# Will this change to a Trainium2 kernel pass its check?

The kernel runs 3 model parts in a row (swinl, fnetl, tinyllama) on the 8 cores of one Trainium2 chip. It is written with Tile and Bass and kept as a source tree under src/, which a build step joins into one file. The check builds it, runs it in the instruction-level simulator with the race detector on, and compares the outputs with a reference. The source before the change passes.

## The change

~~~diff
--- a/src/common/vectors.py
+++ b/src/common/vectors.py
@@ -1,11 +1,9 @@
 from src.common import evac
 from src.common.kinds import BF16, P
-def width(kn, names):
-    return sum(kn.ins[n].shape[0] // P for n in names)
-def views(kn, cols, names):
+def views(kn, cols, names, size=None):
     at, out = 0, {}
     for n in names:
-        k = kn.ins[n].shape[0] // P
+        k = size or kn.ins[n].shape[0] // P
         out[n] = cols[:, at : at + k]
         at += k
     return out
@@ -22,12 +20,12 @@
         k = kn.ins[n].shape[0] // P
         queue.dma_start(out=tile[:, at : at + k], in_=kn.ins[n][:].rearrange("(p k) -> p k", k=k))
         at += k
-def blocks(kn, rows, cols, names, bank):
-    nc, n = kn.nc, width(kn, names)
+def blocks(kn, rows, cols, names, bank, size=None):
+    nc, n = kn.nc, sum(size or kn.ins[x].shape[0] // P for x in names)
     ps = kn.psum("vec_ps", [P, n], BF16, bank)
     nc.tensor.transpose(ps[:], rows[:n, :], kn["ident"][:n, :n])
     evac.copy(nc, "v", cols[:, :n], ps[:])
-    return views(kn, cols, names)
+    return views(kn, cols, names, size)
 def runs(kn, loaded, cols, names):
     kn.nc.vector.tensor_copy(cols[:], loaded[:])
     return views(kn, cols, names)
--- a/src/schedule.py
+++ b/src/schedule.py
@@ -32,18 +32,15 @@
     stream.issue(s_load.tokens(kn))
     s_load.small(kn)
     consts.make(kn)
-    s_load.bias_table(kn)
     warm.make(kn)
     warm.spin(kn, 10, 7)
     ex.open(PHASES[0])
-    stream.issue(s_load.half_weights(kn, ("w_k", "w_q"), 0))
+    stream.issue(s_load.head_weights(kn, ("w_q", "w_k")))
     swinl.begin(kn)
     warm.spin(kn, 4, 7)
     stream.issue(s_load.bias(kn, 0))
-    stream.issue(s_load.half_weights(kn, ("w_v",), 0))
-    stream.issue(s_load.half_weights(kn, ("w_k", "w_q"), 1))
+    stream.issue(s_load.head_weights(kn, ("w_v",)))
     stream.issue(s_load.bias(kn, 1))
-    stream.issue(s_load.half_weights(kn, ("w_v",), 1))
     stream.issue(s_load.bias(kn, 2))
     stream.issue(s_load.spread_tokens(kn))
     stream.issue(s_load.weights(kn, ("w_o", "w_up", "w_down")))
--- a/src/swinl/attention.py
+++ b/src/swinl/attention.py
@@ -1,21 +1,21 @@
 from src.common import evac
 from src.common.kinds import ACT, ALU, BF16, F32, P, X
-from src.swinl.config import DIM, WINDOW
+from src.swinl.config import DIM, ROUND, WINDOW
 from src.swinl.plan import E_RING, T_RING
 S_BANKS, T_BANKS, O_BANK = (0, 1, 2), (3, 4), 5
-def heads(u):
-    return 2 * (u // 4), u % 4
 class Attention:
     def __init__(self, kn):
         self.kn, self.s, self.e, self.tp, self.eT, self.o = kn, {}, {}, {}, {}, {}
         kn.new("mixT")
     def scores(self, u):
-        kn, nc, (m, r) = self.kn, self.kn.nc, heads(u)
+        kn, nc, m, r = self.kn, self.kn.nc, u // ROUND, u % ROUND
         s = self.s[u] = kn.psum("s", [P, 2, WINDOW], F32, S_BANKS[u % len(S_BANKS)])
-        nc.tensor.matmul(s[:], kn["mirror"][:], kn[f"pb{u // 4}"][:, u % 4].rearrange("p j i -> p i j"), start=True, stop=False)
-        rows = slice(32 * r, 32 * r + 32)
+        pb, rows = kn[f"pb{m}"], slice(32 * r, 32 * r + 32)
         for i in range(2):
-            nc.tensor.matmul(s[:, i, :], kn["qT"][rows, m + i, :], kn["kT"][rows, m + i, :], start=False, stop=i == 1)
+            nc.tensor.matmul(s[:, i, :], kn["mirror"][:], pb[:, r, i * P : i * P + WINDOW], start=i == 0, stop=False)
+        for i in range(2):
+            q = kn["qT"][rows, m, (1 - i) * P : (2 - i) * P]
+            nc.tensor.matmul(s[:, i, :], q, kn["kT"][rows, m, :], start=False, stop=i == 1)
     def soft(self, u):
         kn, nc, s = self.kn, self.kn.nc, self.s[u]
         top, e = kn.new(f"top{u % E_RING}"), kn.new(f"e{u % E_RING}")
@@ -33,25 +33,28 @@
         self.eT[u] = self.kn.new(f"eT{u % T_RING}")
         evac.copy(self.kn.nc, eng, self.eT[u][:], self.tp[u][:])
     def values(self, u):
-        kn, nc, (m, r) = self.kn, self.kn.nc, heads(u)
+        kn, nc, m, r = self.kn, self.kn.nc, u // ROUND, u % ROUND
         if r == 0:
-            self.o[u // 4] = kn.psum("o", [P, 8, DIM + 1], F32, O_BANK)
+            self.o[m] = kn.psum("o", [P, 2, ROUND, DIM + 1], F32, O_BANK)
         for i in range(2):
             for c in range(2):
-                nc.tensor.matmul(self.o[u // 4][:, 4 * i + r, :], self.eT[u][:, i, c, :], kn["v"][:, c, 4 * (m + i) + r, :], start=c == 0, stop=c == 1)
-    def finish(self, rnd):
-        kn, nc, o = self.kn, self.kn.nc, self.o[rnd]
-        inv, mix = kn.new(f"inv{rnd}"), kn.new(f"mix{rnd}")
-        nc.vector.reciprocal(inv[:], o[:, :, DIM])
+                nc.tensor.matmul(self.o[m][:, i, r, :], self.eT[u][:, i, c, :], kn["v"][:, c, u, :], start=c == 0, stop=c == 1)
+    def finish(self, m):
+        kn, nc, o = self.kn, self.kn.nc, self.o[m]
+        inv, mix = kn.new(f"inv{m}"), kn.new(f"mix{m}")
+        nc.vector.reciprocal(inv[:], o[:, :, :, DIM].rearrange("p i r -> p (i r)"))
         out = mix[:].rearrange("p (h d) -> p h d", d=DIM)
-        nc.vector.tensor_tensor(out, o[:, :, :DIM], inv[:].unsqueeze(2).broadcast_to([P, 8, DIM]), ALU.mult)
-        kn.ex.scatter_rows(f"spread{rnd}", mix[:])
-    def mix_turn(self, rnd, bank, engines):
+        src = o[:].rearrange("p i r d -> p (i r) d")[:, :, :DIM]
+        nc.vector.tensor_tensor(out, src, inv[:].unsqueeze(2).broadcast_to([P, 2 * ROUND, DIM]), ALU.mult)
+        kn.ex.scatter_rows(f"spread{m}", mix[:])
+    def mix_turn(self, m, bank, engines):
         kn, nc = self.kn, self.kn.nc
         ps = kn.psum("mixT_ps", [P, 2, P], F32, bank)
-        for i in range(2):
-            nc.tensor.matmul(ps[:, i, :], kn[f"spread{rnd}"][:, i * P : (i + 1) * P], kn["perm"][:], start=True, stop=True)
-        for i in range(2):
-            k = 2 * rnd + i
-            evac.add(nc, engines[i], kn["mixT"][:, k, :], ps[:, i, :], kn.s_cols2["swinl_b_v"][:, k : k + 1])
+        for half in range(2):
+            for i in range(2):
+                src = kn[f"spread{m}"][:, i * P : (i + 1) * P]
+                nc.tensor.matmul(ps[:, half, :], src, kn["perm_heads"][:, half, 1 - i, :], start=i == 0, stop=i == 1)
+        for half in range(2):
+            k = 3 * half + m
+            evac.add(nc, engines[half], kn["mixT"][:, k, :], ps[:, half, :], kn.s_cols2["swinl_b_v"][:, k : k + 1])
 
--- a/src/swinl/config.py
+++ b/src/swinl/config.py
@@ -1,10 +1,11 @@
 D = 768
 KT = 6
-HEADS = 24
+HEADS = 12
 DIM = 32
 WINDOW = 256
-UNITS = 12
-OWN = 128
+OWN = 384
+MT = 3
+ROUND = 4
 FF = 384
 FT = 3
 EPS = 1e-5
--- a/src/swinl/layer.py
+++ b/src/swinl/layer.py
@@ -2,19 +2,19 @@
 from src.common.kinds import F32, P
 from src.swinl import mlp, norms, order, proj, qkv, sums
 from src.swinl.attention import Attention
-from src.swinl.config import BLOCKS, BLOCKS2, FT, LATE, RUNS, RUNS2
+from src.swinl.config import BLOCKS, BLOCKS2, FT, LATE, MT, RUNS, RUNS2
 def begin(kn):
     norms.first_stats(kn)
     cols = vectors.runs(kn, kn["s_run"], kn.new("s_runs"), RUNS)
     norms.first_turn(kn, cols)
-    kn.s_cols = vectors.blocks(kn, kn["s_rows"], kn.new("s_cols"), BLOCKS, 7)
+    kn.s_cols = vectors.blocks(kn, kn["s_rows"], kn.new("s_cols"), BLOCKS, 7, MT)
     qkv.begin(kn)
 def second_vectors(kn):
     kn.s_cols2 = vectors.blocks(kn, kn["s_rows2"], kn.new("s_cols2"), BLOCKS2, 7)
     kn.s_runs2 = vectors.runs(kn, kn["s_run2"], kn.new("s_runs2"), RUNS2)
 def attention(kn):
     at = Attention(kn)
-    order.run(kn, at, kn.s_cols, lambda: second_vectors(kn))
+    order.run(kn, at, lambda: second_vectors(kn))
     proj.begin(kn)
     warm.spin(kn, 4, 3)
     at.mix_turn(2, 2, "vs")
--- a/src/swinl/load.py
+++ b/src/swinl/load.py
@@ -1,7 +1,7 @@
 import concourse.bass as bass
 from src.common import vectors
-from src.common.kinds import BF16, CORES, P
-from src.swinl.config import BIAS_ROW, BIAS_SPAN, BIAS_ZERO, BLOCKS, BLOCKS2, HALVES, OWN, RUNS, RUNS2, SH, UNITS, WINDOW
+from src.common.kinds import CORES, P
+from src.swinl.config import BIAS_ROW, BIAS_SPAN, BIAS_ZERO, BLOCKS, BLOCKS2, HEADS, MT, OWN, ROUND, RUNS, RUNS2, SH, WINDOW
 def blocks(src):
     return src[:, :].rearrange("(k p) n -> p k n", p=P)
 def runs(src):
@@ -15,34 +15,25 @@
     x = kn.new("x_mine")
     return [(x, [(x[r * SH : (r + 1) * SH, :], kn.ins["swinl_x"][bass.ds(kn.pid * SH + r * P, SH), :]) for r in range(CORES)])]
 def small(kn):
-    first = BIAS_ZERO - (P - 1) - kn.half * OWN
-    table = kn.new("table")
-    for a in range(3):
-        for i in range(2):
-            src = bass.AP(kn.ins["swinl_pos_bias"], first + (8 * a + 4 * i) * BIAS_ROW, [[BIAS_ROW, 4], [1, BIAS_SPAN]])
-            kn.nc.scalar.dma_start(out=table[4 * a : 4 * a + 4, i, :], in_=src)
-    vectors.load_runs(kn, kn.nc.sync, kn.new("s_run"), RUNS)
-    vectors.load_blocks(kn, kn.nc.sync, kn.new("s_rows"), BLOCKS)
+    q, rows = kn.nc.scalar, kn.new("s_rows")
+    vectors.load_runs(kn, q, kn.new("s_run"), RUNS)
+    for i, n in enumerate(BLOCKS):
+        q.dma_start(out=rows[i * MT : (i + 1) * MT, :], in_=kn.ins[n][:].rearrange("(k p) -> k p", p=P)[bass.ds(kn.half * MT, MT), :])
 def late_small(kn):
     q = kn.nc.gpsimd
     vectors.load_blocks(kn, q, kn.new("s_rows2"), BLOCKS2)
     vectors.load_runs(kn, q, kn.new("s_run2"), RUNS2)
     q.dma_start(out=kn.new("s_flat")[:], in_=kn.ins["swinl_b_o"][:].unsqueeze(0))
     q.dma_start(out=kn.new("b_down")[:], in_=kn.ins["swinl_b_down"][:].partition_broadcast(P))
-def bias_table(kn):
-    nc = kn.nc
-    nc.gpsimd.tensor_copy(kn.new("pairs")[:].rearrange("a u i -> a i u"), kn["table"][:])
-    kn.bias_dram = nc.dram_tensor("bias_table", [UNITS, BIAS_SPAN * 2], BF16)
-    nc.gpsimd.dma_start(out=kn.bias_dram[:, :], in_=kn["pairs"][:].rearrange("a u i -> a (u i)"))
-def bias(kn, a):
-    src = bass.AP(kn.bias_dram, 4 * a * 2 * BIAS_SPAN, [[2, P], [2 * BIAS_SPAN, 4], [1, 2 * WINDOW]])
-    pb = kn.new(f"pb{a}")
-    return [(pb, [(pb[:].rearrange("p a j i -> p a (j i)"), src)], kn.bias_dram[:, :])]
-def half_weights(kn, names, i):
+def bias(kn, m):
+    pb = kn.new(f"pb{m}")
+    first = (kn.half * HEADS + m * ROUND) * BIAS_ROW + BIAS_ZERO - (P - 1) - P
+    return [(pb, [(pb[:], bass.AP(kn.ins["swinl_pos_bias"], first, [[1, P], [BIAS_ROW, ROUND], [1, BIAS_SPAN]]))])]
+def head_weights(kn, names):
     out = []
     for n in names:
-        t = kn.new(f"{n}{i}")
-        out.append((t, [(t[:], runs(kn.ins["swinl_" + n])[:, :, HALVES[i][0] : HALVES[i][1]])]))
+        t = kn.new(n)
+        out.append((t, [(t[:], runs(kn.ins["swinl_" + n])[:, :, bass.ds(kn.half * OWN, OWN)])]))
     return out
 def weights(kn, names):
     out = []
--- a/src/swinl/order.py
+++ b/src/swinl/order.py
@@ -1,36 +1,36 @@
 from src.swinl import qkv
 ORDER = (
-    "q0 k0 q1 k1 S0 S1 S2 v00 v10 T0 S3 q2 k2 T1 P0 q3 k3 T2 P1 S4 v01 T3 P2 S5 v11 P3 F0 T4 S6 "
-    "q4 k4 T5 P4 S7 q5 k5 T6 P5 S8 T7 P6 S9 P7 F1 T8 S10 T9 P8 S11 T10 P9 T11 P10 P11 F2 B X0 X1"
+    "q0 k0 S0 S1 S2 v0 v1 T0 S3 q1 k1 T1 P0 S4 T2 P1 S5 T3 P2 S6 q2 k2 P3 F0 T4 S7 T5 P4 S8 T6 P5 S9 T7 P6 S10 P7 F1 "
+    "T8 S11 T9 P8 T10 P9 T11 P10 P11 F2 B X0 X1"
 ).split()
-TAKE = "vsvvvsvvvsvs"
-VALUE = {"00": "s", "10": "v", "01": "s", "11": "s"}
+TAKE = "vsvvsvvsvvsv"
+VALUE = "ss"
 BANKS = (6, 7)
-def run(kn, at, cols, between):
+def run(kn, at, between):
     turn = 0
     for step in ORDER:
-        what, arg = step[0], step[1:]
+        what, arg = step[0], int(step[1:] or 0)
         bank = BANKS[turn % 2]
         if what in "qkvX":
             turn += 1
         if what == "q":
-            qkv.query(kn, cols, int(arg), bank)
+            qkv.query(kn, arg, bank)
         elif what == "k":
-            qkv.key(kn, cols, int(arg), bank, "v")
+            qkv.key(kn, arg, bank, "v")
         elif what == "v":
-            qkv.value(kn, int(arg[0]), int(arg[1]), bank, VALUE[arg])
+            qkv.value(kn, arg, bank, VALUE[arg])
         elif what == "S":
-            at.scores(int(arg))
-            at.soft(int(arg))
+            at.scores(arg)
+            at.soft(arg)
         elif what == "T":
-            at.turn(int(arg))
-            at.take(int(arg), TAKE[int(arg)])
+            at.turn(arg)
+            at.take(arg, TAKE[arg])
         elif what == "P":
-            at.values(int(arg))
+            at.values(arg)
+        elif what == "F":
+            at.finish(arg)
         elif what == "B":
             between()
-        elif what == "F":
-            at.finish(int(arg))
         else:
-            at.mix_turn(int(arg), bank, "vv")
+            at.mix_turn(arg, bank, "vv")
 
--- a/src/swinl/plan.py
+++ b/src/swinl/plan.py
@@ -1,30 +1,26 @@
 from src.common.kinds import BF16, CORES, F32, P
-from src.swinl.config import BIAS_SPAN, D, DIM, EARLY, FF, FT, HEADS, KT, LATE, OWN, SH, SLIDE, UNITS, WIDE, WINDOW
+from src.swinl.config import BIAS_SPAN, D, DIM, EARLY, FF, FT, HEADS, KT, LATE, MT, OWN, ROUND, SH, SLIDE, WIDE, WINDOW
 E_RING, T_RING = 4, 3
 PLAN = {
     "x_win0": ([P, D], BF16, "start", "s_norm"),
     "x_win1": ([P, D], BF16, "start", "s_norm"),
     "x_mine": ([P, D], BF16, "start", "s_proj"),
     "w_o": ([P, KT, D], BF16, "start", "s_proj"),
-    "pb0": ([P, UNITS // 3, WINDOW, 2], BF16, "start", "s_attn"),
-    "pb1": ([P, UNITS // 3, WINDOW, 2], BF16, "start", "s_attn"),
-    "pb2": ([P, UNITS // 3, WINDOW, 2], BF16, "start", "s_attn"),
     "w_up": ([P, KT, FF], BF16, "start", "f_mlp"),
     "w_down": ([P, FT, D], BF16, "start", "t_up"),
     "perm": ([P, P], BF16, "start", "s_proj"),
+    "perm_heads": ([P, 2, 2, P], BF16, "start", "s_proj"),
     "perm_early": ([P, 96], BF16, "start", "t_up"),
     "slide": ([P, SLIDE], BF16, "start", "s_attn"),
     "own_slide": ([P, P], BF16, "start", "t_up"),
-    "table": ([UNITS, 2, BIAS_SPAN], BF16, "start", "s_attn"),
-    "pairs": ([UNITS, BIAS_SPAN, 2], BF16, "start", "s_attn"),
     "b_down": ([P, D], BF16, "start", "s_proj"),
     "sel16": ([P, 2, 32], BF16, "start", "t_up"),
     "sel16_wide": ([P, CORES, SH], F32, "start", "s_attn"),
-    "s_rows": ([12, P], BF16, "start", "s_attn"),
+    "s_rows": ([6, P], BF16, "start", "s_attn"),
     "s_rows2": ([6, P], BF16, "start", "s_attn"),
     "s_run": ([P, 12], BF16, "start", "s_norm"),
     "s_run2": ([P, 15], BF16, "start", "s_attn"),
-    "s_cols": ([P, 12], F32, "start", "s_attn"),
+    "s_cols": ([P, 6], F32, "start", "s_attn"),
     "s_cols2": ([P, 6], F32, "start", "s_attn"),
     "s_runs": ([P, 12], F32, "start", "s_norm"),
     "s_runs2": ([P, 15], F32, "start", "f_mlp"),
@@ -32,8 +28,8 @@
     "h0": ([P, D], BF16, "s_norm", "s_norm"),
     "h1": ([P, D], BF16, "s_norm", "s_norm"),
     "hT": ([P, KT, WINDOW], BF16, "s_norm", "s_attn"),
-    "qT": ([P, KT, OWN], BF16, "s_attn", "s_attn"),
-    "kT": ([P, KT, WINDOW], BF16, "s_attn", "s_attn"),
+    "qT": ([P, MT, WINDOW], BF16, "s_attn", "s_attn"),
+    "kT": ([P, MT, WINDOW], BF16, "s_attn", "s_attn"),
     "v": ([P, 2, HEADS, DIM + 1], BF16, "s_attn", "s_attn"),
     "mixT": ([P, KT, P], BF16, "s_attn", "s_proj"),
     "x1b": ([P, D], BF16, "s_proj", "t_up"),
@@ -52,8 +48,9 @@
     "y0_early": ([EARLY * SH, D], BF16, "t_up", "end"),
 }
 for _n in ("w_q", "w_k", "w_v"):
-    for _i in range(2):
-        PLAN[f"{_n}{_i}"] = ([P, KT, D // 2], BF16, "start", "s_attn")
+    PLAN[_n] = ([P, KT, OWN], BF16, "start", "s_attn")
+for _i in range(MT):
+    PLAN[f"pb{_i}"] = ([P, ROUND, BIAS_SPAN], BF16, "start", "s_attn")
 for _i in range(E_RING):
     PLAN[f"e{_i}"] = ([P, 2, WINDOW], BF16, "s_attn", "s_attn")
     PLAN[f"top{_i}"] = ([P, 2], F32, "s_attn", "s_attn")
--- a/src/swinl/proj.py
+++ b/src/swinl/proj.py
@@ -9,12 +9,12 @@
     for ps, (a, b) in zip(kn.o_ps, HALVES):
         nc.tensor.matmul(ps[:], kn["one_row"][:], kn["s_flat"][:, a:b], start=True, stop=False)
         nc.tensor.matmul(ps[:], kn["perm"][:], kn["x_mine"][:, a:b], start=False, stop=False)
-        for k in range(4):
+        for k in (0, 1, 3, 4):
             nc.tensor.matmul(ps[:], kn["mixT"][:, k, :], kn["w_o"][:, k, a:b], start=False, stop=False)
 def finish(kn):
     nc, mv = kn.nc, kn["mv"][:, 2]
     for n, (ps, (a, b)) in enumerate(zip(kn.o_ps, HALVES)):
-        for k in (4, 5):
+        for k in (2, 5):
             nc.tensor.matmul(ps[:], kn["mixT"][:, k, :], kn["w_o"][:, k, a:b], start=False, stop=k == KT - 1)
         norm.part_stats(nc, kn["bn"][:, 2], n, ps[:])
     norm.finish_stats(nc, kn["bn"][:, 2], mv, kn["eps5"][:])
--- a/src/swinl/qkv.py
+++ b/src/swinl/qkv.py
@@ -1,25 +1,24 @@
-import concourse.bass as bass
 from src.common import evac
 from src.common.kinds import ALU, F32, P
-from src.swinl.config import DIM, HALVES, KT, OWN, SCALE, WINDOW
+from src.swinl.config import DIM, KT, OWN, SCALE, WINDOW
 def begin(kn):
     kn.new("qT"), kn.new("kT")
     v = kn.new("v")
-    kn.nc.vector.memset(v[:, :, :, DIM : DIM + 1], 1.0)
-def query(kn, cols, m, bank):
-    nc, ps = kn.nc, kn.psum("q_ps", [P, OWN], F32, bank)
+    kn.nc.gpsimd.memset(v[:, :, :, DIM : DIM + 1], 1.0)
+def project(kn, name, m, bank):
+    nc, ps = kn.nc, kn.psum("p_ps", [P, WINDOW], F32, bank)
     for k in range(KT):
-        nc.tensor.matmul(ps[:], kn[f"w_q{m // 3}"][:, k, (m % 3) * P : (m % 3 + 1) * P], kn["hT"][:, k, bass.ds(kn.half * OWN, OWN)], start=k == 0, stop=k == KT - 1)
-    nc.vector.tensor_scalar(kn["qT"][:, m, :], ps[:], cols["swinl_b_q"][:, m : m + 1], SCALE, ALU.add, ALU.mult)
-def key(kn, cols, m, bank, eng):
-    nc, ps = kn.nc, kn.psum("k_ps", [P, WINDOW], F32, bank)
+        nc.tensor.matmul(ps[:], kn[name][:, k, m * P : (m + 1) * P], kn["hT"][:, k, :], start=k == 0, stop=k == KT - 1)
+    return ps
+def query(kn, m, bank):
+    ps = project(kn, "w_q", m, bank)
+    kn.nc.vector.tensor_scalar(kn["qT"][:, m, :], ps[:], kn.s_cols["swinl_b_q"][:, m : m + 1], SCALE, ALU.add, ALU.mult)
+def key(kn, m, bank, eng):
+    ps = project(kn, "w_k", m, bank)
+    evac.add(kn.nc, eng, kn["kT"][:, m, :], ps[:], kn.s_cols["swinl_b_k"][:, m : m + 1])
+def value(kn, t, bank, eng):
+    nc, ps = kn.nc, kn.psum("v_ps", [P, OWN], F32, bank)
     for k in range(KT):
-        nc.tensor.matmul(ps[:], kn[f"w_k{m // 3}"][:, k, (m % 3) * P : (m % 3 + 1) * P], kn["hT"][:, k, :], start=k == 0, stop=k == KT - 1)
-    evac.add(nc, eng, kn["kT"][:, m, :], ps[:], cols["swinl_b_k"][:, m : m + 1])
-def value(kn, t, n, bank, eng):
-    nc, (a, b) = kn.nc, HALVES[n]
-    ps = kn.psum("v_ps", [P, b - a], F32, bank)
-    for k in range(KT):
-        nc.tensor.matmul(ps[:], kn["hT"][:, k, t * P : (t + 1) * P], kn[f"w_v{n}"][:, k, :], start=k == 0, stop=k == KT - 1)
-    evac.copy(nc, eng, kn["v"][:, t, a // DIM : b // DIM, :DIM], ps[:].rearrange("p (h d) -> p h d", d=DIM))
+        nc.tensor.matmul(ps[:], kn["hT"][:, k, t * P : (t + 1) * P], kn["w_v"][:, k, :], start=k == 0, stop=k == KT - 1)
+    evac.copy(nc, eng, kn["v"][:, t, :, :DIM], ps[:].rearrange("p (h d) -> p h d", d=DIM))
 
--- a/src/swinl/spread.py
+++ b/src/swinl/spread.py
@@ -3,12 +3,16 @@
 from src.common.kinds import P
 from src.swinl.config import EARLY, PLACE, SH, SLIDE_AT
 def perm(kn):
-    t, e = kn.new("perm"), kn.new("perm_early")
-    kn.nc.gpsimd.memset(e[:], 0.0)
+    t, e, h, ident, q = kn.new("perm"), kn.new("perm_early"), kn.new("perm_heads"), kn["ident"], kn.nc.gpsimd
+    q.memset(h[:], 0.0)
+    q.memset(e[:], 0.0)
     for r, at in PLACE.items():
-        kn.nc.gpsimd.tensor_copy(t[:, at : at + SH], kn["ident"][:, r * SH : (r + 1) * SH])
+        q.tensor_copy(t[:, at : at + SH], ident[:, r * SH : (r + 1) * SH])
         if r < EARLY:
-            kn.nc.gpsimd.tensor_copy(e[:, r * SH : (r + 1) * SH], kn["ident"][:, at : at + SH])
+            q.tensor_copy(e[:, r * SH : (r + 1) * SH], ident[:, at : at + SH])
+        for half in range(2):
+            src = (r // 2 * 2 + half) * SH
+            q.tensor_copy(h[:, half, r % 2, at : at + SH], ident[:, src : src + SH])
 def slides(kn):
     nc, t = kn.nc, kn.new("slide")
     nc.gpsimd.memset(t[:], 0.0)
~~~

## Review

The change moves the attention split from query rows to heads. This look asks which files src/ holds, so that the loaders and the exchange can be opened.

~~~text
$ wc -l src/*
    1 src/NAME
  206 src/build.py
   43 src/common/arena.py
   24 src/common/consts.py
   17 src/common/context.py
   16 src/common/evac.py
   33 src/common/exchange.py
    9 src/common/kinds.py
   20 src/common/newton.py
   11 src/common/norm.py
    4 src/common/order.py
    6 src/common/stages.py
   19 src/common/stream.py
    5 src/common/tables.py
    3 src/common/turn.py
   33 src/common/vectors.py
    8 src/common/warm.py
   13 src/fnetl/config.py
   31 src/fnetl/dft.py
   27 src/fnetl/load.py
   20 src/fnetl/mlp.py
   40 src/fnetl/norms.py
   10 src/fnetl/out.py
   53 src/fnetl/plan.py
   33 src/fnetl/prep.py
   28 src/fnetl/sums.py
   18 src/main.py
  139 src/schedule.py
   56 src/swinl/attention.py
   25 src/swinl/config.py
   44 src/swinl/layer.py
   53 src/swinl/load.py
   27 src/swinl/mlp.py
   28 src/swinl/norms.py
   35 src/swinl/order.py
   70 src/swinl/plan.py
   50 src/swinl/proj.py
   24 src/swinl/qkv.py
   23 src/swinl/spread.py
   29 src/swinl/sums.py
   11 src/tinyllama/config.py
   24 src/tinyllama/down.py
   19 src/tinyllama/fold.py
   41 src/tinyllama/gate_up.py
   20 src/tinyllama/handover.py
   27 src/tinyllama/load.py
   25 src/tinyllama/plan.py
 1501 total
~~~

Hazards to settle: bias rows read past the input, head-to-mixT ordering, order feasibility. The bias and exchange constants they use lie in config. This look asks which values BIAS_ROW, BIAS_ZERO, BIAS_SPAN, SH, PLACE, BLOCKS and BLOCKS2 have.

~~~text
$ cat -n src/swinl/config.py | sed -n '1,25p'
1	D = 768
2	KT = 6
3	HEADS = 24
4	DIM = 32
5	WINDOW = 256
6	UNITS = 12
7	OWN = 128
8	FF = 384
9	FT = 3
10	EPS = 1e-5
11	SCALE = 0.176776695
12	BIAS_ROW = 2047
13	BIAS_ZERO = 1023
14	BIAS_SPAN = 384
15	HALVES = ((0, 384), (384, 768))
16	SH = 16
17	LATE, EARLY = 3, 5
18	FIRST_LATE = 5
19	WIDE = 1024
20	BLOCKS = ["swinl_" + n for n in ("b_q", "b_k")]
21	BLOCKS2 = ["swinl_b_v"]
22	RUNS = ["swinl_" + n for n in ("g_a", "b_a")]
23	RUNS2 = ["swinl_" + n for n in ("g_m", "b_m", "b_up")]
24	PLACE = {5: 0, 6: 32, 7: 64, 0: 16, 1: 48, 2: 80, 3: 96, 4: 112}
25	SLIDE_AT, SLIDE = 112, 240
~~~

config.py gave BIAS_ROW 2047, BIAS_ZERO 1023, SH 16 and PLACE. Offsets read within a bias row run up to 768+127+383=1278, inside one row of 2047. The mix tiles now hold two query blocks of four heads, sent by scatter_rows. This look asks which rows of mix go to which core and where they land in spread.

~~~text
$ cat -n src/common/exchange.py | sed -n '1,33p'
1	from contextlib import ExitStack
2	from src.common.kinds import GROUP
3	from src.common.order import wait_for
4	class Exchange:
5	    def __init__(self, kn):
6	        self.kn, self.block, self.sems, self.marks, self.phase = kn, None, {}, {}, 0
7	    def open(self, names):
8	        kn = self.kn
9	        self.close()
10	        self.block, self.phase = ExitStack(), self.phase + 1
11	        outs = [kn.new(n)[:] for n in names]
12	        self.cc = self.block.enter_context(
13	            kn.tc.collective(replica_groups=GROUP, shared_outs=outs, sems=len(names), stream=f"phase{self.phase % 2}")
14	        )
15	        self.sems = dict(zip(names, self.cc.sems))
16	    def close(self):
17	        if self.block is not None:
18	            self.block.close()
19	            self.block = None
20	    def _send(self, name, out, mine, behind, **pattern):
21	        inc = self.cc.remote_dma_broadcast_einops(out, mine, remote_sem=self.sems[name], **pattern)
22	        if behind is not None:
23	            wait_for(self.kn.tc, self.cc.last_trigger, self.marks[behind], "send behind an arrival")
24	        self.marks[name] = self.cc.wait_inc(self.sems[name], inc, acquire=[out])
25	    def gather(self, name, mine, behind=None):
26	        self._send(name, self.kn[name][:], mine, behind, repeat="R p f -> S p R f")
27	    def scatter_rows(self, name, mine, rows=None):
28	        out = self.kn[name][:] if rows is None else self.kn[name][:rows]
29	        self._send(name, out, mine, None, rearrange="R (S p) n -> S (R p) n")
30	    def slices(self, name, mine):
31	        self._send(name, self.kn[name][:], mine, None, rearrange="R p S f -> S p R f")
32	    def columns(self, name, mine):
33	        self._send(name, self.kn[name][:], mine, None, repeat="R p j f -> S p j R f")
~~~

scatter_rows sends row block S of every source R to rows R of destination S. Scores now start the accumulation with start=True on half 0 of the bank and start=False on half 1, which needs a clear reaching the whole bank. This look asks where docs/ define the start flag's reach.

~~~text
$ grep -rnE 'start=|start flag|start_tensor|zero region|pending|accumulat' docs
(library or docs, not printed)
~~~

docs/trainium-docs/engines/06-advanced-details.md lines 153-159 say that start clears the written bits of the 2 KiB bank on the quadrants that the matmul writes, and that a later product without start overwrites where the bit is clear. The grep before pointed to docs/trainium-docs/memories/02-psum.md line 13 for the zero region. This look asks what that page says of several groups in one bank.

~~~text
$ cat -n docs/trainium-docs/memories/02-psum.md | sed -n '8,70p'
(library or docs, not printed)
~~~

02-psum.md lines 13-14 confirm one start clears the whole bank for the quadrants written, so half 1 overwrites. This look asks what the rest of the current attention code does: soft, turn and take, which the change leaves in place.

~~~text
$ cat -n src/swinl/attention.py | sed -n '1,56p'
1	from src.common import evac
2	from src.common.kinds import ACT, ALU, BF16, F32, P, X
3	from src.swinl.config import DIM, WINDOW
4	from src.swinl.plan import E_RING, T_RING
5	S_BANKS, T_BANKS, O_BANK = (0, 1, 2), (3, 4), 5
6	def heads(u):
7	    return 2 * (u // 4), u % 4
8	class Attention:
9	    def __init__(self, kn):
10	        self.kn, self.s, self.e, self.tp, self.eT, self.o = kn, {}, {}, {}, {}, {}
11	        kn.new("mixT")
12	    def scores(self, u):
13	        kn, nc, (m, r) = self.kn, self.kn.nc, heads(u)
14	        s = self.s[u] = kn.psum("s", [P, 2, WINDOW], F32, S_BANKS[u % len(S_BANKS)])
15	        nc.tensor.matmul(s[:], kn["mirror"][:], kn[f"pb{u // 4}"][:, u % 4].rearrange("p j i -> p i j"), start=True, stop=False)
16	        rows = slice(32 * r, 32 * r + 32)
17	        for i in range(2):
18	            nc.tensor.matmul(s[:, i, :], kn["qT"][rows, m + i, :], kn["kT"][rows, m + i, :], start=False, stop=i == 1)
19	    def soft(self, u):
20	        kn, nc, s = self.kn, self.kn.nc, self.s[u]
21	        top, e = kn.new(f"top{u % E_RING}"), kn.new(f"e{u % E_RING}")
22	        nc.vector.tensor_reduce(top[:], s[:], X, ALU.max, negate=True)
23	        for i in range(2):
24	            nc.scalar.activation(e[:, i, :], s[:, i, :], ACT.Exp, bias=top[:, i : i + 1])
25	        self.e[u] = e
26	    def turn(self, u):
27	        kn, nc, e = self.kn, self.kn.nc, self.e[u]
28	        ps = self.tp[u] = kn.psum("eT_ps", [P, 2, 2, P], BF16, T_BANKS[u % len(T_BANKS)])
29	        for i in range(2):
30	            for c in range(2):
31	                nc.tensor.transpose(ps[:, i, c, :], e[:, i, c * P : (c + 1) * P], kn["ident"][:])
32	    def take(self, u, eng):
33	        self.eT[u] = self.kn.new(f"eT{u % T_RING}")
34	        evac.copy(self.kn.nc, eng, self.eT[u][:], self.tp[u][:])
35	    def values(self, u):
36	        kn, nc, (m, r) = self.kn, self.kn.nc, heads(u)
37	        if r == 0:
38	            self.o[u // 4] = kn.psum("o", [P, 8, DIM + 1], F32, O_BANK)
39	        for i in range(2):
40	            for c in range(2):
41	                nc.tensor.matmul(self.o[u // 4][:, 4 * i + r, :], self.eT[u][:, i, c, :], kn["v"][:, c, 4 * (m + i) + r, :], start=c == 0, stop=c == 1)
42	    def finish(self, rnd):
43	        kn, nc, o = self.kn, self.kn.nc, self.o[rnd]
44	        inv, mix = kn.new(f"inv{rnd}"), kn.new(f"mix{rnd}")
45	        nc.vector.reciprocal(inv[:], o[:, :, DIM])
46	        out = mix[:].rearrange("p (h d) -> p h d", d=DIM)
47	        nc.vector.tensor_tensor(out, o[:, :, :DIM], inv[:].unsqueeze(2).broadcast_to([P, 8, DIM]), ALU.mult)
48	        kn.ex.scatter_rows(f"spread{rnd}", mix[:])
49	    def mix_turn(self, rnd, bank, engines):
50	        kn, nc = self.kn, self.kn.nc
51	        ps = kn.psum("mixT_ps", [P, 2, P], F32, bank)
52	        for i in range(2):
53	            nc.tensor.matmul(ps[:, i, :], kn[f"spread{rnd}"][:, i * P : (i + 1) * P], kn["perm"][:], start=True, stop=True)
54	        for i in range(2):
55	            k = 2 * rnd + i
56	            evac.add(nc, engines[i], kn["mixT"][:, k, :], ps[:, i, :], kn.s_cols2["swinl_b_v"][:, k : k + 1])
~~~

Rings in ORDER fit: e3 reuse at S7 follows T3, eT reuse at T3 follows P0. attention.py supplies scores to values; the norms and hT come before. This look asks how the loads and runs in load.py order features.

~~~text
$ cat -n src/swinl/load.py | sed -n '1,53p'
1	import concourse.bass as bass
2	from src.common import vectors
3	from src.common.kinds import BF16, CORES, P
4	from src.swinl.config import BIAS_ROW, BIAS_SPAN, BIAS_ZERO, BLOCKS, BLOCKS2, HALVES, OWN, RUNS, RUNS2, SH, UNITS, WINDOW
5	def blocks(src):
6	    return src[:, :].rearrange("(k p) n -> p k n", p=P)
7	def runs(src):
8	    return src[:, :].rearrange("(p k) n -> p k n", p=P)
9	def tokens(kn):
10	    win = [kn.new(f"x_win{t}") for t in range(2)]
11	    kn.half = kn.pid % 2
12	    first = (kn.pid // 2) * WINDOW
13	    return [(win[t], [(win[t][:], kn.ins["swinl_x"][bass.ds(first + t * P, P), :])]) for t in range(2)]
14	def spread_tokens(kn):
15	    x = kn.new("x_mine")
16	    return [(x, [(x[r * SH : (r + 1) * SH, :], kn.ins["swinl_x"][bass.ds(kn.pid * SH + r * P, SH), :]) for r in range(CORES)])]
17	def small(kn):
18	    first = BIAS_ZERO - (P - 1) - kn.half * OWN
19	    table = kn.new("table")
20	    for a in range(3):
21	        for i in range(2):
22	            src = bass.AP(kn.ins["swinl_pos_bias"], first + (8 * a + 4 * i) * BIAS_ROW, [[BIAS_ROW, 4], [1, BIAS_SPAN]])
23	            kn.nc.scalar.dma_start(out=table[4 * a : 4 * a + 4, i, :], in_=src)
24	    vectors.load_runs(kn, kn.nc.sync, kn.new("s_run"), RUNS)
25	    vectors.load_blocks(kn, kn.nc.sync, kn.new("s_rows"), BLOCKS)
26	def late_small(kn):
27	    q = kn.nc.gpsimd
28	    vectors.load_blocks(kn, q, kn.new("s_rows2"), BLOCKS2)
29	    vectors.load_runs(kn, q, kn.new("s_run2"), RUNS2)
30	    q.dma_start(out=kn.new("s_flat")[:], in_=kn.ins["swinl_b_o"][:].unsqueeze(0))
31	    q.dma_start(out=kn.new("b_down")[:], in_=kn.ins["swinl_b_down"][:].partition_broadcast(P))
32	def bias_table(kn):
33	    nc = kn.nc
34	    nc.gpsimd.tensor_copy(kn.new("pairs")[:].rearrange("a u i -> a i u"), kn["table"][:])
35	    kn.bias_dram = nc.dram_tensor("bias_table", [UNITS, BIAS_SPAN * 2], BF16)
36	    nc.gpsimd.dma_start(out=kn.bias_dram[:, :], in_=kn["pairs"][:].rearrange("a u i -> a (u i)"))
37	def bias(kn, a):
38	    src = bass.AP(kn.bias_dram, 4 * a * 2 * BIAS_SPAN, [[2, P], [2 * BIAS_SPAN, 4], [1, 2 * WINDOW]])
39	    pb = kn.new(f"pb{a}")
40	    return [(pb, [(pb[:].rearrange("p a j i -> p a (j i)"), src)], kn.bias_dram[:, :])]
41	def half_weights(kn, names, i):
42	    out = []
43	    for n in names:
44	        t = kn.new(f"{n}{i}")
45	        out.append((t, [(t[:], runs(kn.ins["swinl_" + n])[:, :, HALVES[i][0] : HALVES[i][1]])]))
46	    return out
47	def weights(kn, names):
48	    out = []
49	    for n in names:
50	        t = kn.new(n)
51	        order = blocks if n == "w_o" else runs
52	        out.append((t, [(t[:], order(kn.ins["swinl_" + n]))]))
53	    return out
~~~

perm_heads selects spread rows by source core, so source order and pairing matter. This look asks how the identity, mirror and GROUP are built, and who else reads the perm, mirror and spread tiles.

~~~text
$ grep -rnE 'mirror|GROUP|ident|"perm|spread|CORES =|memset' src
src/swinl/sums.py:7:        nc.tensor.matmul(ps[:, r, :], kn["ident"][:], got[:, c, :], start=c == 0, stop=c == CORES - 1)
src/swinl/sums.py:13:        nc.tensor.matmul(ps[:], kn["perm_early"][:], kn["x1b"][:, a:b], start=True, stop=False)
src/swinl/proj.py:11:        nc.tensor.matmul(ps[:], kn["perm"][:], kn["x_mine"][:, a:b], start=False, stop=False)
src/swinl/proj.py:31:        turn_runs(nc, kn.h2_ps[i], kn["h2"], kn["ident"], range(3 * i, 3 * i + 3), KT)
src/swinl/spread.py:6:    t, e = kn.new("perm"), kn.new("perm_early")
src/swinl/spread.py:7:    kn.nc.gpsimd.memset(e[:], 0.0)
src/swinl/spread.py:9:        kn.nc.gpsimd.tensor_copy(t[:, at : at + SH], kn["ident"][:, r * SH : (r + 1) * SH])
src/swinl/spread.py:11:            kn.nc.gpsimd.tensor_copy(e[:, r * SH : (r + 1) * SH], kn["ident"][:, at : at + SH])
src/swinl/spread.py:14:    nc.gpsimd.memset(t[:], 0.0)
src/swinl/spread.py:16:        nc.gpsimd.tensor_copy(t[quad : quad + 32, SLIDE_AT : SLIDE_AT + SH], kn["ident"][quad : quad + 32, quad : quad + SH])
src/swinl/spread.py:21:    nc.gpsimd.memset(sel[:], 0.0)
src/swinl/plan.py:14:    "perm": ([P, P], BF16, "start", "s_proj"),
src/swinl/plan.py:15:    "perm_early": ([P, 96], BF16, "start", "t_up"),
src/swinl/plan.py:64:    PLAN[f"spread{_i}"] = ([P, 256], BF16, "start", "s_proj")
src/swinl/attention.py:15:        nc.tensor.matmul(s[:], kn["mirror"][:], kn[f"pb{u // 4}"][:, u % 4].rearrange("p j i -> p i j"), start=True, stop=False)
src/swinl/attention.py:31:                nc.tensor.transpose(ps[:, i, c, :], e[:, i, c * P : (c + 1) * P], kn["ident"][:])
src/swinl/attention.py:48:        kn.ex.scatter_rows(f"spread{rnd}", mix[:])
src/swinl/attention.py:53:            nc.tensor.matmul(ps[:, i, :], kn[f"spread{rnd}"][:, i * P : (i + 1) * P], kn["perm"][:], start=True, stop=True)
src/swinl/load.py:14:def spread_tokens(kn):
src/swinl/qkv.py:8:    kn.nc.vector.memset(v[:, :, :, DIM : DIM + 1], 1.0)
src/swinl/norms.py:15:        turn_runs(nc, ps[i], h, kn["ident"], range(3 * i, 3 * i + 3), KT)
src/schedule.py:9:from src.swinl import proj, spread
src/schedule.py:17:    ["spread0", "spread1", "spread2", "late_all"],
src/schedule.py:48:    stream.issue(s_load.spread_tokens(kn))
src/schedule.py:51:    spread.perm(kn)
src/schedule.py:52:    spread.slides(kn)
src/schedule.py:53:    spread.sel16(kn)
src/common/turn.py:1:def turn_runs(nc, ps, src, ident, ks, n):
src/common/turn.py:3:        nc.tensor.transpose(ps[:, i, :], src[:, k::n], ident[:])
src/common/warm.py:4:    kn.nc.vector.memset(kn.new("zeros")[:], 0.0)
src/common/kinds.py:8:CORES = 8
src/common/kinds.py:9:GROUP = [list(range(CORES))]
src/common/consts.py:3:    "ident": ([P, P], BF16, "start", "end"),
src/common/consts.py:4:    "mirror": ([P, P], BF16, "start", "s_attn"),
src/common/consts.py:11:    ident, mirror = kn.new("ident"), kn.new("mirror")
src/common/consts.py:12:    for t, sign in ((ident, -1), (mirror, 1)):
src/common/consts.py:13:        nc.gpsimd.memset(t[:], 1.0)
src/common/consts.py:17:        nc.vector.memset(kn.new(name)[:], value)
src/common/consts.py:20:    q.memset(wide[:], 1.0)
src/common/vectors.py:28:    nc.tensor.transpose(ps[:], rows[:n, :], kn["ident"][:n, :n])
(58 lines in all)
~~~

Sources 2w+half agree with load.py lines 11-12. The new loads slice by kn.half. Is a dynamic slice after rearrange used elsewhere in src/?

~~~text
$ grep -rnE 'ds\(|bass\.AP' src
src/swinl/spread.py:17:    nc.gpsimd.tensor_copy(kn.new("own_slide")[:], t[:, bass.ds(SLIDE_AT - kn.pid * SH, P)])
src/swinl/attention.py:6:def heads(u):
src/swinl/attention.py:13:        kn, nc, (m, r) = self.kn, self.kn.nc, heads(u)
src/swinl/attention.py:36:        kn, nc, (m, r) = self.kn, self.kn.nc, heads(u)
src/swinl/load.py:13:    return [(win[t], [(win[t][:], kn.ins["swinl_x"][bass.ds(first + t * P, P), :])]) for t in range(2)]
src/swinl/load.py:16:    return [(x, [(x[r * SH : (r + 1) * SH, :], kn.ins["swinl_x"][bass.ds(kn.pid * SH + r * P, SH), :]) for r in range(CORES)])]
src/swinl/load.py:22:            src = bass.AP(kn.ins["swinl_pos_bias"], first + (8 * a + 4 * i) * BIAS_ROW, [[BIAS_ROW, 4], [1, BIAS_SPAN]])
src/swinl/load.py:38:    src = bass.AP(kn.bias_dram, 4 * a * 2 * BIAS_SPAN, [[2, P], [2 * BIAS_SPAN, 4], [1, 2 * WINDOW]])
src/swinl/qkv.py:12:        nc.tensor.matmul(ps[:], kn[f"w_q{m // 3}"][:, k, (m % 3) * P : (m % 3 + 1) * P], kn["hT"][:, k, bass.ds(kn.half * OWN, OWN)], start=k == 0, stop=k == KT - 1)
src/tinyllama/down.py:10:        z = kn["z"][:, bass.ds((kn.pid % 4) * 2 + i, 1), :].rearrange("p k t -> p (k t)")
src/build.py:175:    def needs(a, b, seen):  # whether loading a needs b loaded first
src/build.py:177:        return any(x == b or (x not in seen and needs(x, b, seen)) for x in LOADED[a].strong - {a})
src/build.py:185:            if x not in begun and (x in m.strong or not any(needs(x, y, set()) for y in begun - set(order))):
~~~

In layer.py, begin calls qkv.begin, which now runs the v memset on GpSimd. This look asks what stands around qkv.begin and what follows order.run.

~~~text
$ cat -n src/swinl/layer.py | sed -n '1,44p'
1	from src.common import vectors, warm
2	from src.common.kinds import F32, P
3	from src.swinl import mlp, norms, order, proj, qkv, sums
4	from src.swinl.attention import Attention
5	from src.swinl.config import BLOCKS, BLOCKS2, FT, LATE, RUNS, RUNS2
6	def begin(kn):
7	    norms.first_stats(kn)
8	    cols = vectors.runs(kn, kn["s_run"], kn.new("s_runs"), RUNS)
9	    norms.first_turn(kn, cols)
10	    kn.s_cols = vectors.blocks(kn, kn["s_rows"], kn.new("s_cols"), BLOCKS, 7)
11	    qkv.begin(kn)
12	def second_vectors(kn):
13	    kn.s_cols2 = vectors.blocks(kn, kn["s_rows2"], kn.new("s_cols2"), BLOCKS2, 7)
14	    kn.s_runs2 = vectors.runs(kn, kn["s_run2"], kn.new("s_runs2"), RUNS2)
15	def attention(kn):
16	    at = Attention(kn)
17	    order.run(kn, at, kn.s_cols, lambda: second_vectors(kn))
18	    proj.begin(kn)
19	    warm.spin(kn, 4, 3)
20	    at.mix_turn(2, 2, "vs")
21	    proj.finish(kn)
22	    proj.turn(kn)
23	def late(kn):
24	    kn.new("hid_late"), kn.new("hid_early")
25	    for m in range(FT):
26	        mlp.up(kn, "late", (0, LATE), m, 2 + m)
27	    for r in range(LATE):
28	        out = kn.new(f"late_part{r}")
29	        mlp.down(kn, "late", r, out, ((5, 0), (1, 2), (3, 4))[r], "vs")
30	        mlp.send_late(kn, r, out)
31	def late_sum(kn, between):
32	    ps = kn.psum("x_ps", [P, LATE, P], F32, 5)
33	    kn.new("x")
34	    for r in range(LATE):
35	        sums.late(kn, r, ps, "v")
36	        if r < len(between):
37	            between[r]()
38	def early_up(kn, tiles, ms=range(FT)):
39	    for m in ms:
40	        mlp.up(kn, "early", tiles, m, (6, 7, 0)[m])
41	def early_down(kn, r, banks):
42	    out = kn.new(f"early_part{r}")
43	    mlp.down(kn, "early", r, out, banks, "vs")
44	    mlp.send_early(kn, r, out)
~~~

layer.py lines 15-22 keep proj.begin before mix_turn(2) and proj.finish after, fitting k 0,1,3,4 and 2,5. Still open is how the library lowers a dynamic slice of a rearranged DRAM view. Will the changed kernel pass the check?

## Verdict

1. The change gives each core 12 heads and both query blocks of its window, instead of 24 heads and one block.
2. PSUM accumulation weighs most: scores starts half 0 with start=True and half 1 without. 02-psum.md lines 13-14 say that the clear covers the bank on the quadrants written, so half 1 overwrites.
3. Bias: index 768 + (127 - q) + 128i + j equals 1023 + j - (128(1 - i) + q), matching the query block 1 - i; the maximum 1278 stays within row 2047.
4. Exchange: source 2w + half sends block 1 - i in columns of i; perm_heads[half, 1 - i] selects that source for PLACE, and k = 3*half + m is the feature block. proj reads k 0, 1, 3, 4 before X2 and 2, 5 after it.
5. Rings in ORDER: S7 follows T3, T3 follows P0, P4 follows F0, P8 follows F1; q2 and k2 precede S8, so no wait points forward.
6. Open: the dynamic slice after rearrange has no precedent in src/ for DRAM; likely accepted.

Forecast: passes.

## The check

~~~text
tile_stack_swinl_fnetl_tinyllama.py: 45 modules, 1331 lines
Relative error of output 0 in the simulator: 4.618e-03
Relative error of output 1 in the simulator: 6.333e-03
Relative error of output 2 in the simulator: 7.783e-03
1 passed
~~~

## What the pass rests on

The changed kernel passed with relative errors of 4.618e-03, 6.333e-03 and 7.783e-03, so the dynamic slices left open were accepted. Does the result rest on a single bank-wide clear in scores, so that a second start=True on half 1 loses the bias of half 0?

In scores one start=True, on half 0, clears the written bits of the whole 2 KiB bank, and the mirror product of half 1 overwrites its own columns without a clear. That leaves the bits of half 0 set, so its query-key product adds to the position bias. With start=True on half 1 too, the second clear drops those bits, and the query-key product of half 0 overwrites the bias. Query block 1, which half 0 holds, would then lose its bias, and the kernel should fail with wrong values.

~~~diff
--- a/src/swinl/attention.py
+++ b/src/swinl/attention.py
@@ -12,7 +12,7 @@
         s = self.s[u] = kn.psum("s", [P, 2, WINDOW], F32, S_BANKS[u % len(S_BANKS)])
         pb, rows = kn[f"pb{m}"], slice(32 * r, 32 * r + 32)
         for i in range(2):
-            nc.tensor.matmul(s[:, i, :], kn["mirror"][:], pb[:, r, i * P : i * P + WINDOW], start=i == 0, stop=False)
+            nc.tensor.matmul(s[:, i, :], kn["mirror"][:], pb[:, r, i * P : i * P + WINDOW], start=True, stop=False)
         for i in range(2):
             q = kn["qT"][rows, m, (1 - i) * P : (2 - i) * P]
             nc.tensor.matmul(s[:, i, :], q, kn["kT"][rows, m, :], start=False, stop=i == 1)
~~~

Wrong values are likely: the build and the run should end without a message of a race or deadlock, and the comparison should fail, most likely at output 0, because half of the query rows lose the position bias.

~~~text
tile_stack_swinl_fnetl_tinyllama.py: 45 modules, 1331 lines
E   concourse.bass_interp.WorkerFailure: Worker process crashed during simulation: 1 (exit code 1), 2 (exit code 1), 3 (exit code 1), 4 (exit code 1), 5 (exit code 1), 6 (exit code 1), 7 (exit code 1), 8 (exit code 1)
E   Worker 1 raised RuntimeError: I-496: start=True matmul into s_84_494 clears the has_written bits of its PSUM bank on partitions 0-127 while an accumulation group is still open there (no stop=True yet): that group's next start=False matmul would overwrite its partial sums instead of accumulating
E   caused by RuntimeError: in instruction I-496: OpDebugInfo(OpDebugInfoData { op_name: None, tensorizer_id: None, filename: Some("tile_stack_swinl_fnetl_tinyllama.py"), lineno: Some(682), bass_funcname: Some("swinl_attention__Attention.scores"), kernel_name: Some("test_tile_stack_swinl_fnetl_tinyllama:timed_kernel"), 
E   (The other workers' errors are in this exception's `raised`, and on stderr.)
1 failed
~~~

## Why

In src/swinl/attention.py, scores fills each PSUM tile s with two mirror products, then two query-key products; start=True stands on the mirror product of half 0 alone. The changed kernel passed in that form. With start=True on half 1 too, worker 1 raised at I-496 in scores: a start=True matmul into s clears the has_written bits of its bank while an accumulation group is open there. No run isolates the head split or the new loads, or shows a lost bias.

The try slipped at its forecast of wrong values at the comparison: the simulator raised a RuntimeError in scores first.

In these runs, scores held with one start=True per s tile, ahead of its start=False products, and failed with a second start=True while the group was open.

Read before the verdict: src/swinl/config.py:1-25, src/common/exchange.py:1-33, docs/trainium-docs/memories/02-psum.md:8-70, src/swinl/attention.py:1-56, src/swinl/load.py:1-53, src/swinl/layer.py:1-44.
